# Will this change to a Trainium2 kernel pass its check?

The kernel runs 3 model parts in a row (beit, qwen317, starcoder3) on the 8 cores of one Trainium2 chip. It is written with Tile and Bass and kept as a source tree under src/, which a build step joins into one file. The check builds it, runs it in the instruction-level simulator with the race detector on, and compares the outputs with a reference. The source before the change passes.

## The change

~~~diff
--- a/src/beit/mix.py
+++ b/src/beit/mix.py
@@ -1,10 +1,10 @@
 from src.beit.config import DH, HEADS, TILES
-from src.beit.scores import READ
+from src.beit.scores import READ, done
 from src.common import turn
-from src.common.core import ALU
+from src.common.core import ALU, BF
 from src.common.order import after
 def turn_head(k, n, head):
-    k.pe.wait_ge(k.s[f"r{head}"], 2 * (READ + n + 1))
+    k.pe.wait_ge(k.s[f"r{head}"], done(n))
     turn.transposes(k, 2 * n + head, k["p"][:, n % 2, head, :], TILES)
     turn.copy_out(k, 2 * n + head, k["pt"][:, head, :], TILES, act=head == 1)
 def emit(k, n):
@@ -12,16 +12,19 @@
     pe.wait_ge(k.s["r2"], 2 * (READ + n))
     for head in range(HEADS):
         pe.wait_ge(k.s["tb"], 2 * n + head + 1)
+        e = slice(head * DH, head * DH + DH)
         for r in range(TILES):
-            i = pe.matmul(k.ps[2][:, head * 128 : head * 128 + 128], k["v"][:, r, head * 128 : head * 128 + 128], k["pt"][:, head, r * 128 : r * 128 + 128],
-                          start=r == 0, stop=r == TILES - 1, skip_group_check=True)
+            i = pe.matmul(k.ps[2][:, e], k["pt"][:, head, r * 128 : r * 128 + 128], k["v"][:, r, e], start=r == 0, stop=r == TILES - 1, skip_group_check=True)
     i.then_inc(k.s["a.av"], 1)
-    for head in range(HEADS):
-        mine, ones = (slice(0, DH), slice(DH, 128)) if head == 0 else (slice(DH, 128), slice(0, DH))
-        c = slice(head * 128, head * 128 + 128)
-        after(v.reciprocal(out=k["rec"][mine, 0:128], in_=k.ps[2][ones, c]), k.s["a.av"], n + 1).then_inc(dv, 1)
-    for head in range(HEADS):
-        mine = slice(0, DH) if head == 0 else slice(DH, 128)
-        i = v.tensor_tensor(out=k["mixT"][mine, n % 2, :], in0=k.ps[2][mine, head * 128 : head * 128 + 128], in1=k["rec"][mine, 0:128], op=ALU.mult)
-        after(i, dv, 4 * n + head + 1).then_inc(dv, 1)
+    v.wait_ge(k.s["r0"], done(n))
+    after(v.reciprocal(out=k["rcp"][:, n % 2, :], in_=k["psum"][:, n % 2, :]), k.s["r1"], done(n)).then_inc(dv, 1)
+    v.wait_ge(k.s["a.av"], n + 1)
+    wide = k["rcp"][:, n % 2, :].unsqueeze(2).to_broadcast([128, HEADS, DH])
+    out, ps = (t.rearrange("p (h d) -> p h d", h=HEADS) for t in (k["mixn"][:, n % 2, :], k.ps[2][:, 0:128]))
+    after(v.tensor_tensor(out=out, in0=ps, in1=wide, op=ALU.mult), dv, 2 * n + 1).then_inc(dv, 1)
+def flip(k, n):
+    k.pe.wait_ge(k.s["a.dv"], 2 * n + 2)
+    out = k.ps[2][:].bitcast(BF)[:, 512:640]
+    k.pe.transpose(out, k["mixn"][:, n % 2, :], k["ident"][:]).then_inc(k.s["a.t1"], 1)
+    after(k.act.copy(out=k["mixT"][:, n % 2, :], in_=out), k.s["a.t1"], n + 1).then_inc(k.s["a.me"], 1)
 
--- a/src/beit/oproj.py
+++ b/src/beit/oproj.py
@@ -4,7 +4,7 @@
 def emit(k, n):
     if n == 0:
         stream.need(k, W_O)
-    k.pe.wait_ge(k.s["a.dv"], 4 * n + 4)
+    k.pe.wait_ge(k.s["a.me"], n + 1)
     for h in range(2):
         i = k.pe.matmul(k.ps[2][:, h * 512 : h * 512 + 512], k["mixT"][:, n % 2, :], k["b_wo"][:, h * 512 : h * 512 + 512], start=True, stop=True)
     i.then_inc(k.s["a.op"], 1)
--- a/src/beit/plan.py
+++ b/src/beit/plan.py
@@ -4,14 +4,14 @@
 WEIGHTS = [("b_wqkv", (128, KT, 384), BF), ("b_wo", (128, 1024), BF), ("b_wup", (128, KT, HID), BF), ("b_wdn", (128, KH, 1024), BF)]
 OWNED = [("xo", (128, TILES, 128), BF), ("xb", (128, TILES, 128), F32), ("y0", (128, TILES, 128), BF), ("bl", (128, 128), F32), ("bm", (128, 128), F32)]
 ATTEND = [
-    ("x80", (OWN, 1024), BF), ("xn", (OWN, 1024), BF), ("hs0", (128, KT, OWN), BF), ("hc", (128, KT, T), BF), ("v", (128, TILES, 256), BF),
+    ("x80", (OWN, 1024), BF), ("xn", (OWN, 1024), BF), ("hs0", (128, KT, OWN), BF), ("hc", (128, KT, T), BF), ("v", (128, TILES, 128), BF),
     ("qT", (128, T), BF), ("kT", (128, T), BF), ("pb", (128, HEADS, 1152), BF), ("pt", (128, HEADS, T), BF),
-    ("rec", (128, 128), F32), ("mixT", (128, 2, 128), BF), ("nmax", (128, 2, HEADS), F32),
+    ("psum", (128, 2, HEADS), F32), ("rcp", (128, 2, HEADS), F32), ("mixn", (128, 2, 128), BF), ("mixT", (128, 2, 128), BF), ("nmax", (128, 2, HEADS), F32),
     ("st80", (OWN, 12), F32), ("mv80", (OWN, 2), F32), ("ve80", (OWN, 1), F32), ("rs80", (OWN, 1), F32),
 ]
 FFN = [("fc", (128, 2, KT, 128), BF), ("hid", (128, 2, HID), BF), ("hidT", (128, 2, KH, 128), BF)]
 ARRIVE = [("hr", (128, 2, 8, KT // 2 * OWN), BF)]
-SEMS = ("c.x", "c.xo", "c.pb", "l.dve", "l.pool", "l.pe", "l.act", "q.pe", "q.dve", "q.act", "a.sc", "a.mx", "a.av", "a.dv", "a.op", "o.pl")
+SEMS = ("c.x", "c.xo", "c.pb", "l.dve", "l.pool", "l.pe", "l.act", "q.pe", "q.dve", "q.act", "a.sc", "a.mx", "a.av", "a.dv", "a.t1", "a.me", "a.op", "o.pl")
 FAR = ("x.h0", "x.h1") + tuple(f"x.s{n}" for n in range(TILES)) + tuple(f"x.g{n}" for n in range(TILES)) + ("x.y0",)
 def place(k):
     arena.place(k, WEIGHTS, arena.WA, arena.WB)
--- a/src/beit/qkv.py
+++ b/src/beit/qkv.py
@@ -36,9 +36,7 @@
                           start=False, stop=kt == KT - 1, skip_group_check=True)
         if t >= 3:
             i.then_inc(k.s["q.pe"], 1)
-    dst = k["v"][:].rearrange("p i (a d) -> p i a d", d=64)[:, :, 0:4:3, :]
-    src = k.ps[2][:, 0:640].rearrange("p (i a d) -> p i a d", a=2, d=64)
-    k.act.wait_ge(k.s["c.dve"], 12)
-    after(k.act.copy(out=dst[:, 0:4], in_=src[:, 0:4]), k.s["q.pe"], 3).then_inc(k.s["r2"], 1)
-    after(k.dve.tensor_copy(out=dst[:, 4], in_=src[:, 4]), k.s["q.pe"], 4).then_inc(k.s["r2"], 1)
+    dst, src = k["v"][:].rearrange("p i e -> p (i e)"), k.ps[2]
+    after(k.act.copy(out=dst[:, 0:512], in_=src[:, 0:512]), k.s["q.pe"], 3).then_inc(k.s["r2"], 1)
+    after(k.dve.tensor_copy(out=dst[:, 512:640], in_=src[:, 512:640]), k.s["q.pe"], 4).then_inc(k.s["r2"], 1)
 
--- a/src/beit/scores.py
+++ b/src/beit/scores.py
@@ -1,8 +1,8 @@
-from src.beit.config import DH, HEADS, ORDER, T
+from src.beit.config import DH, ORDER, T
 from src.common.core import ACTF, ALU, AX
 from src.common.order import after
 READ = 2
-def emit(k, n, head):
+def matmul(k, n, head):
     pe, ps, i = k.pe, k.ps[head], ORDER[n]
     e = slice(head * DH, head * DH + DH)
     pe.wait_ge(k.s[f"r{head}"], 2 * (READ + n))
@@ -16,8 +16,11 @@
         pe.matmul(ps[:, a:b], k["qT"][e, i * 128 : i * 128 + 128], k["kT"][e, a:b], start=True, stop=False)
         last = pe.matmul(ps[:, a:b], k["anti"][:], k["pb"][:, head, at + a : at + b], start=False, stop=True)
     last.then_inc(k.s["a.sc"], 1)
+def soft(k, n, head):
     s, m = 2 * n + head, k["nmax"][:, n % 2, head : head + 1]
-    after(k.dve.tensor_reduce(out=m, in_=ps[:, 0:T], axis=AX.X, op=ALU.max, negate=True), k.s["a.sc"], s + 1).then_inc(k.s["a.mx"], 1)
-    i = k.act.activation(out=k["p"][:, n % 2, head, :], in_=ps[:, 0:T], func=ACTF.Exp, bias=m, scale=1.0)
+    after(k.dve.tensor_reduce(out=m, in_=k.ps[head][:, 0:T], axis=AX.X, op=ALU.max, negate=True), k.s["a.sc"], s + 1).then_inc(k.s["a.mx"], 1)
+    i = k.act.activation(out=k["p"][:, n % 2, head, :], in_=k.ps[head][:, 0:T], func=ACTF.Exp, bias=m, scale=1.0, accum_out=k["psum"][:, n % 2, head : head + 1])
     after(i, k.s["a.mx"], s + 1).then_inc(k.s[f"r{head}"], 2)
+def done(n):
+    return 2 * (READ + n + 1)
 
--- a/src/common/consts.py
+++ b/src/common/consts.py
@@ -2,16 +2,15 @@
 from src.common.order import after
 MASKED = -(2.0**100)
 SEMS = ("c.dve", "c.pool")
-DVE_ALL, POOL_ALL = 15, 4
 TABLE = [
     ("ident", (128, 128), BF), ("anti", (128, 128), BF), ("mask", (128, 128), BF), ("same", (128, 16), F32), ("mean8", (128, 128), F32),
-    ("spread", (8, 128), BF), ("ones", (1, 512), BF), ("ones32", (1, 128), F32), ("eps6", (1, 3), F32), ("eps5", (1, 3), F32), ("mhalf", (128, 4), F32), ("ones128", (128, 128), BF),
+    ("spread", (8, 128), BF), ("ones", (1, 512), BF), ("ones32", (1, 128), F32), ("eps6", (1, 3), F32), ("eps5", (1, 3), F32), ("mhalf", (128, 4), F32),
 ]
 def emit(k):
     v, g, dv, pl = k.dve, k.pool, k.s["c.dve"], k.s["c.pool"]
     fills = [(k["ident"][:], 0.0), (k["anti"][:], 0.0), (k["mask"][:], 0.0), (k["spread"][:], 0.0), (k["ones"][:], 1.0), (k["ones32"][:], 1.0),
              (k["mhalf"][:], -0.5), (k["eps6"][:], 0.0), (k["eps6"][:, 1:2], 1e-6), (k["eps5"][:], 0.0), (k["eps5"][:, 1:2], 1e-5),
-             (k["v"][:, :, 64:192], 1.0), (k["ones128"][:], 1.0)]
+             ]
     for n, (ap, value) in enumerate(fills):
         i = v.memset(ap, value)
         (after(i, dv, n) if n in (8, 10) else i).then_inc(dv, 1)
@@ -22,5 +21,5 @@
         after(g.affine_select(out=t, in_=t, compare_op=op, fill=fill, base=base, pattern=pattern, channel_multiplier=1), dv, n + 1).then_inc(pl, 1)
     after(v.tensor_reduce(out=k["same"][:], in_=k["ident"][:].rearrange("p (c t) -> p t c", t=16), axis=AX.X, op=ALU.add), pl, 1).then_inc(dv, 1)
     wide = k["same"][:].unsqueeze(1).to_broadcast([128, 8, 16])
-    after(v.tensor_scalar(out=k["mean8"][:].rearrange("p (c t) -> p c t", t=16), in0=wide, scalar1=0.125, scalar2=None, op0=ALU.mult), dv, 14).then_inc(dv, 1)
+    after(v.tensor_scalar(out=k["mean8"][:].rearrange("p (c t) -> p c t", t=16), in0=wide, scalar1=0.125, scalar2=None, op0=ALU.mult), dv, 12).then_inc(dv, 1)
 
--- a/src/qwen317/mix.py
+++ b/src/qwen317/mix.py
@@ -2,10 +2,16 @@
 from src.common.core import ALU
 from src.common.order import after
 from src.qwen317.config import HEADS
-def emit(k, j, gs, v, g):
+def divide(k, j, gs):
+    v, pn, n = k.dve, k.s["n.pn"], 128 * (j + 1)
+    sem, value = groups.free(gs)
+    after(v.reciprocal(out=k["qrc"][:, j, :], in_=k["qsum"][:, j, :]), k.s[sem], value + 2).then_inc(pn, 1)
+    for h in range(HEADS):
+        i = v.tensor_scalar(out=k["qp"][:, j, h, 0:n], in0=k["qp"][:, j, h, 0:n], scalar1=k["qrc"][:, j, h : h + 1], scalar2=None, op0=ALU.mult)
+        after(i, pn, 3 * j + 1).then_inc(pn, 1)
+def emit(k, j, v, g):
     pe, n = k.pe, j + 1
-    sem, value = groups.free(gs)
-    pe.wait_ge(k.s[sem], value + 2)
+    pe.wait_ge(k.s["n.pn"], 3 * j + 3)
     pe.wait_ge(k.s["tb"], v)
     out = k.ps[3][:].bitcast(k["qp"].dtype)[:, 0 : n * 256]
     for r in range(n):
@@ -17,12 +23,9 @@
     groups.begin(k, g)
     pe.wait_ge(k.s["tb"], v + 1)
     ps = groups.pair(k, g)
-    for at, lhs in ((0, lambda r: k["qv"][:, r, :]), (512, lambda r: k["ones128"][:])):
-        for r in range(n):
-            i = pe.matmul(ps[:, at : at + 256], lhs(r), k["qpt"][:, r * 256 : r * 256 + 256], start=r == 0, stop=r == n - 1)
+    for r in range(n):
+        i = pe.matmul(ps[:, 0:256], k["qraw"][:, r, 384:512], k["qpt"][:, r * 256 : r * 256 + 256], start=r == 0, stop=r == n - 1)
     i.then_inc(k.s["mm"], 1)
-    sem, value = groups.free(g)
-    after(k.dve.reciprocal(out=k["qrec"][:], in_=ps[:, 512:768]), k.s["mm"], g + 1).then_inc(k.s[sem], 1)
-    i = k.dve.tensor_tensor(out=k["qmixT"][:, j, :], in0=ps[:, 0:256], in1=k["qrec"][:], op=ALU.mult)
-    after(i, k.s[sem], value + 1).then_inc(k.s[sem], 1)
+    sem, _ = groups.free(g)
+    after(k.dve.tensor_copy(out=k["qmixT"][:, j, :], in_=ps[:, 0:256]), k.s["mm"], g + 1).then_inc(k.s[sem], 2)
 
--- a/src/qwen317/plan.py
+++ b/src/qwen317/plan.py
@@ -1,15 +1,15 @@
 from src.common import arena
 from src.common.core import BF, F32
 from src.qwen317.config import CHUNKS, HALF, HEADS, HID, KH, KT
-TABLES = [("cos", (128, CHUNKS, 64), BF), ("sin", (128, CHUNKS, 64), BF), ("rot1", (128, CHUNKS, 2, 128), F32), ("rot2", (128, CHUNKS, 2, 128), F32)]
+TABLES = [("cos", (128, CHUNKS, 64), BF), ("sin", (128, CHUNKS, 64), BF), ("rot1", (128, CHUNKS, 384), BF), ("rot2", (128, CHUNKS, 384), BF)]
 OWNED = [("qx2", (128, CHUNKS, 256), F32), ("y1", (128, CHUNKS, 256), BF)]
 ATTEND = [
-    ("qraw", (128, 512), F32), ("qa", (128, 384), F32), ("qb", (128, 384), F32), ("qrow", (128, 384), BF), ("qkT", (128, CHUNKS, 3, 128), BF),
-    ("qv", (128, CHUNKS, 128), BF), ("qpt", (128, 512), BF), ("qmixT", (128, 2, 256), BF),
-    ("qsq", (128, 128), BF), ("qss", (128, CHUNKS, 4), F32), ("qrs", (128, CHUNKS, 4), F32), ("qsc", (128, CHUNKS, 2), F32), ("qnm", (128, CHUNKS, 2), F32), ("qbi", (128, CHUNKS, 2), F32),
+    ("qraw", (128, CHUNKS, 512), BF), ("qa", (128, CHUNKS, 384), BF), ("qb", (128, CHUNKS, 384), BF), ("qrow", (128, CHUNKS, 384), BF), ("qkT", (128, CHUNKS, 3, 128), BF),
+    ("qpt", (128, 512), BF), ("qmixT", (128, 2, 256), BF),
+    ("qsq", (128, 3, 128), BF), ("qsum", (128, CHUNKS, 2), F32), ("qrc", (128, CHUNKS, 2), F32), ("qss", (128, CHUNKS, 4), F32), ("qrs", (128, CHUNKS, 4), F32), ("qsc", (128, CHUNKS, 2), F32), ("qnm", (128, CHUNKS, 2), F32), ("qbi", (128, CHUNKS, 2), F32),
 ]
 FFN = [("qc0", (128, KT, 128), BF), ("qc1", (128, KT, 128), BF), ("qhid", (128, 2, HALF), BF), ("qhidT", (128, 2, KH, 128), BF)]
-SEMS = ("n.cs", "n.rot", "n.act", "n.dv", "n.pl", "n.ex", "n.hid")
+SEMS = ("n.cs", "n.rot", "n.act", "n.dv", "n.pl", "n.ex", "n.pn")
 FAR = ("x.q0", "x.q1", "x.qs0", "x.qs1", "x.qf0", "x.qf1", "x.y1")
 def place(k):
     arena.place(k, ATTEND, arena.WC, arena.WD)
@@ -18,7 +18,6 @@
     arena.place(k, [("q_wdn", (128, KH, 2048), BF)], arena.WA, arena.WB)
     at = arena.place(k, FFN, arena.LIVE + 8 * arena.KIB, arena.END)
     arena.place(k, [("qsil", (128, 2, HALF), F32)], at, arena.END)
-    arena.place(k, [("qrec", (128, 256), F32)], at, arena.END)
     arena.place(k, [("qp", (128, CHUNKS, HEADS, 256), BF)], arena.RSX + 14 * arena.KIB, arena.PART)
     arena.place(k, [(f"qr{j}", (128, 8, 256), BF) for j in range(CHUNKS)], arena.AGX + 10 * arena.KIB, arena.RSX)
     for j, at in ((0, 0), (1, 10)):
--- a/src/qwen317/qkv.py
+++ b/src/qwen317/qkv.py
@@ -3,7 +3,7 @@
 from src.common.order import after
 from src.qwen317.config import DH, EPS, KT, SCALE
 from src.qwen317.plan import W_QKV
-DV, PL = 6, 7
+DV = 7
 def matmul(k, j, g, w):
     unfold.emit(k, k[f"qc{j}"][:], k[f"qr{j}"][:], KT, f"x.q{j}", 16)
     groups.begin(k, g)
@@ -15,46 +15,29 @@
 def rotate(k, j, g):
     v, p, dv, pl, act = k.dve, k.pool, k.s["n.dv"], k.s["n.pl"], k.s["n.act"]
     sem, value = groups.free(g)
-    d0, p0, a0 = DV * j, PL * j, 3 * j
-    if j:
-        k.act.wait_ge(pl, p0)
-        k.act.wait_ge(dv, d0)
-    after(k.act.copy(out=k["qraw"][:], in_=groups.pair(k, g)[:, 0:512]), k.s["mm"], g + 1).then_inc(k.s[sem], 2)
+    d0, a0, ps = DV * j, 4 * j, groups.pair(k, g)
+    raw, qa, qb = k["qraw"][:, j, :], k["qa"][:, j, :], k["qb"][:, j, :]
+    after(k.act.copy(out=raw, in_=ps[:, 0:512]), k.s["mm"], g + 1).then_inc(act, 1)
     for h in range(3):
-        i = k.act.activation(out=k["qsq"][:], in_=k["qraw"][:, h * DH : h * DH + DH], func=ACTF.Square, accum_out=k["qss"][:, j, h : h + 1])
-        after(i, k.s[sem], value + 2) if h == 0 else after(i, act, a0 + h)
-        i.then_inc(act, 1)
-    raw = k["qraw"][:, 0:384].rearrange("p (h s d) -> p h s d", h=3, s=2)
-    qa, qb = (k[t][:].rearrange("p (h s d) -> p h s d", h=3, s=2) for t in ("qa", "qb"))
-    r1, r2 = (k[r][:, j].rearrange("p q (s d) -> p q s d", s=2) for r in ("rot1", "rot2"))
+        i = k.act.activation(out=k["qsq"][:, h, :], in_=ps[:, h * DH : h * DH + DH], func=ACTF.Square, accum_out=k["qss"][:, j, h : h + 1])
+        (after(i, act, a0 + 1) if h == 0 else i).then_inc(*((k.s[sem], 2) if h == 2 else (act, 1)))
     if j == 0:
-        v.wait_ge(k.s["n.rot"], 10)
-    two = [128, 2, 64]
-    wide = k["rot1"][:, j, 0, :].unsqueeze(1).to_broadcast([128, 2, 128])
-    flat = lambda t: k[t][:, 0:256].rearrange("p (h d) -> p h d", h=2)
-    after(v.tensor_tensor(out=flat("qa"), in0=flat("qraw"), in1=wide, op=ALU.mult), k.s[sem], value + 2).then_inc(dv, 1)
+        v.wait_ge(k.s["n.rot"], 18)
+    halves = lambda t: t.rearrange("p (h s d) -> p h s d", h=3, s=2)
+    r2 = k["rot2"][:, j, :].rearrange("p (h s d) -> p h s d", h=3, s=2)
+    after(v.tensor_tensor(out=qa, in0=raw[:, 0:384], in1=k["rot1"][:, j, :], op=ALU.mult), act, a0 + 1).then_inc(dv, 1)
     for s in range(2):
-        v.tensor_tensor(out=qb[:, 0:2, s, :], in0=raw[:, 0:2, 1 - s, :], in1=r2[:, 0, s, :].unsqueeze(1).to_broadcast(two), op=ALU.mult).then_inc(dv, 1)
-    if j:
-        v.wait_ge(k.s["tp"], TURN_ROWS[0] + 1)
-    after(v.tensor_tensor(out=k["qrow"][:, 0:256], in0=k["qa"][:, 0:256], in1=k["qb"][:, 0:256], op=ALU.add), dv, d0 + 3).then_inc(dv, 1)
-    p.wait_ge(k.s[sem], value + 2)
-    p.tensor_tensor(out=k["qa"][:, 256:384], in0=k["qraw"][:, 256:384], in1=k["rot1"][:, j, 1, :], op=ALU.mult).then_inc(pl, 1)
-    for s in range(2):
-        p.tensor_tensor(out=qb[:, 2, s, :], in0=raw[:, 2, 1 - s, :], in1=r2[:, 1, s, :], op=ALU.mult).then_inc(pl, 1)
-    after(p.tensor_tensor(out=k["qa"][:, 256:384], in0=k["qa"][:, 256:384], in1=k["qb"][:, 256:384], op=ALU.add), pl, p0 + 3).then_inc(pl, 1)
-    p.tensor_copy(out=k["qv"][:, j, :], in_=k["qraw"][:, 384:512]).then_inc(pl, 1)
+        v.tensor_tensor(out=halves(qb)[:, :, s, :], in0=halves(raw[:, 0:384])[:, :, 1 - s, :], in1=r2[:, :, s, :], op=ALU.mult).then_inc(dv, 1)
     i = v.tensor_scalar(out=k["qss"][:, j, 0:3], in0=k["qss"][:, j, 0:3], scalar1=1.0 / DH, scalar2=EPS, op0=ALU.mult, op1=ALU.add)
-    after(i, act, a0 + 3).then_inc(dv, 1)
-    after(p.tensor_tensor(out=k["qrs"][:, j, 0:3], in0=k["qss"][:, j, 0:3], in1=k["mhalf"][:, 0:3], op=ALU.pow), dv, d0 + 5).then_inc(pl, 1)
-    if j:
-        p.wait_ge(k.s["tp"], TURN_ROWS[0] + 1)
-    i = p.tensor_scalar(out=k["qrow"][:, 256:384], in0=k["qa"][:, 256:384], scalar1=k["qrs"][:, j, 2:3], scalar2=None, op0=ALU.mult)
-    after(i, pl, p0 + 6).then_inc(pl, 1)
-    after(v.tensor_scalar(out=k["qsc"][:, j, :], in0=k["qrs"][:, j, 0:2], scalar1=SCALE, scalar2=None, op0=ALU.mult), pl, p0 + 6).then_inc(dv, 1)
+    after(i, k.s[sem], value + 2).then_inc(dv, 1)
+    after(p.tensor_tensor(out=k["qrs"][:, j, 0:3], in0=k["qss"][:, j, 0:3], in1=k["mhalf"][:, 0:3], op=ALU.pow), dv, d0 + 4).then_inc(pl, 1)
+    after(v.tensor_tensor(out=k["qrow"][:, j, :], in0=qa, in1=qb, op=ALU.add), dv, d0 + 3).then_inc(dv, 1)
+    v.wait_ge(pl, j + 1)
+    row = k["qrow"][:, j, 256:384]
+    after(v.tensor_scalar(out=row, in0=row, scalar1=k["qrs"][:, j, 2:3], scalar2=None, op0=ALU.mult), dv, d0 + 5).then_inc(dv, 1)
+    v.tensor_scalar(out=k["qsc"][:, j, :], in0=k["qrs"][:, j, 0:2], scalar1=SCALE, scalar2=None, op0=ALU.mult).then_inc(dv, 1)
 def turn_rows(k, j, v):
-    k.pe.wait_ge(k.s["n.dv"], DV * j + 4)
-    k.pe.wait_ge(k.s["n.pl"], PL * j + 7)
-    turn.emit(k, v, k["qkT"][:, j].rearrange("p h t -> p (h t)"), k["qrow"][:], 3)
+    k.pe.wait_ge(k.s["n.dv"], DV * j + 6)
+    turn.emit(k, v, k["qkT"][:, j].rearrange("p h t -> p (h t)"), k["qrow"][:, j, :], 3)
 TURN_ROWS = (15, 16)
 
--- a/src/qwen317/scores.py
+++ b/src/qwen317/scores.py
@@ -17,6 +17,7 @@
     after(k.dve.tensor_tensor(out=k["qbi"][:, j, :], in0=k["qnm"][:, j, :], in1=k["qsc"][:, j, :], op=ALU.mult), k.s["n.ex"], 2 * j + 1).then_inc(k.s["n.ex"], 1)
     sem, _ = groups.free(g)
     for h in range(HEADS):
-        i = k.act.activation(out=k["qp"][:, j, h, 0:n], in_=ps[:, h * 256 : h * 256 + n], func=ACTF.Exp, bias=k["qbi"][:, j, h : h + 1], scale=k["qsc"][:, j, h : h + 1])
+        i = k.act.activation(out=k["qp"][:, j, h, 0:n], in_=ps[:, h * 256 : h * 256 + n], func=ACTF.Exp, bias=k["qbi"][:, j, h : h + 1], scale=k["qsc"][:, j, h : h + 1],
+                             accum_out=k["qsum"][:, j, h : h + 1])
         after(i, k.s["n.ex"], 2 * j + 2).then_inc(k.s[sem], 1)
 
--- a/src/qwen317/tables.py
+++ b/src/qwen317/tables.py
@@ -7,13 +7,15 @@
     g, rot = k.pool, k.s["n.rot"]
     g.wait_ge(k.s["n.cs"], 32)
     g.wait_ge(k.s["c.act"], 1)
-    gain = k["gqk"][:].rearrange("p (q s d) -> p q s d", q=2, s=2)
     for j in range(CHUNKS):
-        r1, r2 = (k[r][:, j].rearrange("p q (s d) -> p q s d", s=2) for r in ("rot1", "rot2"))
-        cos, sin = (k[c][:, j, :].unsqueeze(1).to_broadcast([128, 2, 64]) for c in ("cos", "sin"))
-        for s in range(2):
-            g.tensor_tensor(out=r1[:, :, s, :], in0=gain[:, :, s, :], in1=cos, op=ALU.mult).then_inc(rot, 1)
-            g.tensor_tensor(out=r2[:, :, s, :], in0=gain[:, :, 1 - s, :], in1=sin, op=ALU.mult).then_inc(rot, 1)
-        g.wait_ge(rot, 5 * j + 4)
+        r1, r2 = (k[r][:, j, :].rearrange("p (h s d) -> p h s d", h=3, s=2) for r in ("rot1", "rot2"))
+        for heads, at in (((0, 2), 0), ((2, 3), 128)):
+            n = heads[1] - heads[0]
+            cos, sin = (k[c][:, j, :].unsqueeze(1).to_broadcast([128, n, 64]) for c in ("cos", "sin"))
+            for s in range(2):
+                gain = lambda half: k["gqk"][:, at + half * 64 : at + half * 64 + 64].unsqueeze(1).to_broadcast([128, n, 64])
+                g.tensor_tensor(out=r1[:, slice(*heads), s, :], in0=gain(s), in1=cos, op=ALU.mult).then_inc(rot, 1)
+                g.tensor_tensor(out=r2[:, slice(*heads), s, :], in0=gain(1 - s), in1=sin, op=ALU.mult).then_inc(rot, 1)
+        g.wait_ge(rot, 9 * j + 8)
         g.tensor_scalar(out=r2[:, :, 0, :], in0=r2[:, :, 0, :], scalar1=-1.0, scalar2=None, op0=ALU.mult).then_inc(rot, 1)
 
--- a/src/schedule.py
+++ b/src/schedule.py
@@ -34,16 +34,27 @@
     for name, count in arrived + sent:
         k.pool.wait_ge(k.s[name], 16 * count)
 def beit_layer(k):
-    scores.emit(k, 0, 0)
-    scores.emit(k, 0, 1)
+    for head in range(2):
+        scores.matmul(k, 0, head)
+        scores.soft(k, 0, head)
     k.pe.wait_ge(k.s["c.act"], 1)
     for n in range(5):
-        for head in range(2):
-            if n < 4:
-                scores.emit(k, n + 1, head)
-            mix.turn_head(k, n, head)
+        if n < 4:
+            scores.matmul(k, n + 1, 0)
+        if n:
+            mix.flip(k, n - 1)
+        if n < 4:
+            scores.soft(k, n + 1, 0)
+        mix.turn_head(k, n, 0)
+        if n:
+            oproj.emit(k, n - 1)
+        mix.turn_head(k, n, 1)
+        if n < 4:
+            scores.matmul(k, n + 1, 1)
+            scores.soft(k, n + 1, 1)
         mix.emit(k, n)
-        oproj.emit(k, n)
+    mix.flip(k, 4)
+    oproj.emit(k, 4)
     for n in range(5):
         unit_mid(k, n, n, 1 + n // 2)
     up.emit(k, 0, 0)
@@ -81,10 +92,12 @@
         q_qkv.turn_rows(k, j, q_qkv.TURN_ROWS[j])
     q_scores.emit(k, 0, 12, q_qkv.TURN_ROWS[0])
     q_scores.emit(k, 1, 13, q_qkv.TURN_ROWS[1])
-    q_mix.emit(k, 0, 12, 17, 14)
+    q_mix.divide(k, 0, 12)
+    q_mix.emit(k, 0, 17, 14)
     q_oproj.emit(k, 0, 0, 14, 15, 10)
     q_oproj.emit(k, 0, 1, 14, 16, 11)
-    q_mix.emit(k, 1, 13, 18, 17)
+    q_mix.divide(k, 1, 13)
+    q_mix.emit(k, 1, 18, 17)
     q_oproj.emit(k, 1, 0, 17, 18, 12)
     q_oproj.emit(k, 1, 1, 17, 19, 13)
     for j, (u, sends) in enumerate(((10, 5), (11, 4))):
~~~

## Review

The change reorders the attention phases of both layers, so program order on each engine and the semaphore counts both have to be followed. In which order does src/schedule.py before the change emit the phases of beit_layer, and which steps stand before it?

~~~text
$ cat -n src/schedule.py | sed -n '1,80p'
1	from src import setup
2	from src.beit import ln_in, mid, mix, oproj, out, plan as beit, qkv, scores, down, up
3	from src.common import arena, stream, vectors
4	from src.qwen317 import down as q_down, gate_up, ln_in as q_in, mid as q_mid, mix as q_mix, oproj as q_oproj, out as q_out
5	from src.qwen317 import plan as qwen, qkv as q_qkv, scores as q_scores, tables
6	from src.starcoder3 import down as s_down, ln_in as s_in, out as s_out, plan as star, up as s_up
7	def run(k):
8	    nc = k.nc
9	    with arena.slab(nc):
10	        setup.place(k)
11	        setup.semaphores(k)
12	        with k.tc.tile_critical(name="stack"):
13	            body(k)
14	        for n, name in enumerate(("y0", "y1", "y2")):
15	            nc.sync.dma_start(out=k.outs[n][:, :], in_=k.dram[name][:, :])
16	def body(k):
17	    setup.loads(k)
18	    first = stream.issue(k, 0, beit.loads(k) + qwen.loads(k))
19	    first = stream.issue(k, first, qwen.loads_ffn(k, [("a.op", 5), ("hs0", 16), ("hs1", 16)], [("mm", 10)]))
20	    stream.issue(k, first, star.loads(k, [("mm", 20)], [("mm", 24)]))
21	    setup.constants(k)
22	    ln_in.emit(k)
23	    ln_in.unfold(k)
24	    qkv.open_rows(k)
25	    qkv.emit(k)
26	    vectors.head_gains(k)
27	    mid.prepare(k)
28	    tables.emit(k)
29	    beit_layer(k)
30	    qwen_layer(k)
31	    star_layer(k)
32	    arrived = [("x.y0", 5), ("x.y1", 4), ("x.y2", 6)]
33	    sent = [("ys", 15), ("hs0", 7), ("hs1", 6)] + [(f"ls{n}", 6) for n in range(4)]
34	    for name, count in arrived + sent:
35	        k.pool.wait_ge(k.s[name], 16 * count)
36	def beit_layer(k):
37	    scores.emit(k, 0, 0)
38	    scores.emit(k, 0, 1)
39	    k.pe.wait_ge(k.s["c.act"], 1)
40	    for n in range(5):
41	        for head in range(2):
42	            if n < 4:
43	                scores.emit(k, n + 1, head)
44	            mix.turn_head(k, n, head)
45	        mix.emit(k, n)
46	        oproj.emit(k, n)
47	    for n in range(5):
48	        unit_mid(k, n, n, 1 + n // 2)
49	    up.emit(k, 0, 0)
50	    up.emit(k, 1, 1)
51	    up.turn_hidden(k, 0, 0, 10)
52	    down.emit(k, 0, 2, 10, 5)
53	    up.turn_hidden(k, 1, 1, 11)
54	    down.emit(k, 1, 3, 11, 6)
55	    up.emit(k, 2, 4)
56	    up.emit(k, 3, 5)
57	    up.turn_hidden(k, 2, 4, 12)
58	    down.emit(k, 2, 6, 12, 7)
59	    up.turn_hidden(k, 3, 5, 13)
60	    down.emit(k, 3, 7, 13, 8)
61	    up.emit(k, 4, 8)
62	    up.turn_hidden(k, 4, 8, 14)
63	    down.emit(k, 4, 9, 14, 9)
64	    for j, (u, sends) in enumerate(((5, 3), (6, 4))):
65	        out.total(k, j, u, True)
66	        out.collect(k, j, u)
67	        q_in.stats(k, j, u)
68	        q_in.mean(k, j, u)
69	        q_in.gather(k, j, u, sends)
70	    for n in range(2, 5):
71	        out.total(k, n, 5 + n, False)
72	        out.collect(k, n, 5 + n)
73	def unit_mid(k, n, u, sends):
74	    mid.total(k, n, u)
75	    mid.mean(k, n, u)
76	    mid.gather(k, n, u, sends)
77	def qwen_layer(k):
78	    for j in range(2):
79	        q_qkv.matmul(k, j, 10 + j, 5 + j)
80	        q_qkv.rotate(k, j, 10 + j)
~~~

The lines show beit_layer emitting scores, turn_head, mix and oproj per n, and tables.emit ahead of it; those before line 36 hold the imports, run with the placing and semaphores, and body with the loads, constants, ln_in, qkv, the table steps, the calls of the three layers and the closing Pool waits. Where in src/ do users of the touched names stand: the tiles that move or vanish, the semaphores that change their counts, and the constants semaphores?

~~~text
$ grep -rnE 'ones128|qrec|"rec"|"qv"|"q(raw|row|sum|ss|p)"|DVE_ALL|POOL_ALL|"c\.(dve|pool|act)"|"a\.(dv|av|op|t1|me)"|n\.(rot|act|dv|pl|hid|ex|pn)"|gqk|"v"\]|"ident"' src
src/qwen317/mix.py:10:    out = k.ps[3][:].bitcast(k["qp"].dtype)[:, 0 : n * 256]
src/qwen317/mix.py:14:            i = pe.transpose(out[:, at : at + 128], k["qp"][:, j, h, r * 128 : r * 128 + 128], k["ident"][:])
src/qwen317/mix.py:20:    for at, lhs in ((0, lambda r: k["qv"][:, r, :]), (512, lambda r: k["ones128"][:])):
src/qwen317/mix.py:25:    after(k.dve.reciprocal(out=k["qrec"][:], in_=ps[:, 512:768]), k.s["mm"], g + 1).then_inc(k.s[sem], 1)
src/qwen317/mix.py:26:    i = k.dve.tensor_tensor(out=k["qmixT"][:, j, :], in0=ps[:, 0:256], in1=k["qrec"][:], op=ALU.mult)
src/qwen317/tables.py:7:    g, rot = k.pool, k.s["n.rot"]
src/qwen317/tables.py:9:    g.wait_ge(k.s["c.act"], 1)
src/qwen317/tables.py:10:    gain = k["gqk"][:].rearrange("p (q s d) -> p q s d", q=2, s=2)
src/qwen317/plan.py:7:    ("qraw", (128, 512), F32), ("qa", (128, 384), F32), ("qb", (128, 384), F32), ("qrow", (128, 384), BF), ("qkT", (128, CHUNKS, 3, 128), BF),
src/qwen317/plan.py:8:    ("qv", (128, CHUNKS, 128), BF), ("qpt", (128, 512), BF), ("qmixT", (128, 2, 256), BF),
src/qwen317/plan.py:9:    ("qsq", (128, 128), BF), ("qss", (128, CHUNKS, 4), F32), ("qrs", (128, CHUNKS, 4), F32), ("qsc", (128, CHUNKS, 2), F32), ("qnm", (128, CHUNKS, 2), F32), ("qbi", (128, CHUNKS, 2), F32),
src/qwen317/plan.py:12:SEMS = ("n.cs", "n.rot", "n.act", "n.dv", "n.pl", "n.ex", "n.hid")
src/qwen317/plan.py:21:    arena.place(k, [("qrec", (128, 256), F32)], at, arena.END)
src/qwen317/plan.py:22:    arena.place(k, [("qp", (128, CHUNKS, HEADS, 256), BF)], arena.RSX + 14 * arena.KIB, arena.PART)
src/qwen317/scores.py:13:        i = pe.matmul(ps[:, h * 256 + 128 * j : h * 256 + n], k["ident"][:], k["mask"][:], start=False, stop=True, skip_group_check=True)
src/qwen317/scores.py:16:    after(k.dve.tensor_reduce(out=k["qnm"][:, j, :], in_=s, axis=AX.X, op=ALU.max, negate=True), k.s["mm"], g + 1).then_inc(k.s["n.ex"], 1)
src/qwen317/scores.py:17:    after(k.dve.tensor_tensor(out=k["qbi"][:, j, :], in0=k["qnm"][:, j, :], in1=k["qsc"][:, j, :], op=ALU.mult), k.s["n.ex"], 2 * j + 1).then_inc(k.s["n.ex"], 1)
src/qwen317/scores.py:20:        i = k.act.activation(out=k["qp"][:, j, h, 0:n], in_=ps[:, h * 256 : h * 256 + n], func=ACTF.Exp, bias=k["qbi"][:, j, h : h + 1], scale=k["qsc"][:, j, h : h + 1])
src/qwen317/scores.py:21:        after(i, k.s["n.ex"], 2 * j + 2).then_inc(k.s[sem], 1)
src/qwen317/qkv.py:16:    v, p, dv, pl, act = k.dve, k.pool, k.s["n.dv"], k.s["n.pl"], k.s["n.act"]
src/qwen317/qkv.py:22:    after(k.act.copy(out=k["qraw"][:], in_=groups.pair(k, g)[:, 0:512]), k.s["mm"], g + 1).then_inc(k.s[sem], 2)
src/qwen317/qkv.py:24:        i = k.act.activation(out=k["qsq"][:], in_=k["qraw"][:, h * DH : h * DH + DH], func=ACTF.Square, accum_out=k["qss"][:, j, h : h + 1])
src/qwen317/qkv.py:27:    raw = k["qraw"][:, 0:384].rearrange("p (h s d) -> p h s d", h=3, s=2)
src/qwen317/qkv.py:31:        v.wait_ge(k.s["n.rot"], 10)
src/qwen317/qkv.py:35:    after(v.tensor_tensor(out=flat("qa"), in0=flat("qraw"), in1=wide, op=ALU.mult), k.s[sem], value + 2).then_inc(dv, 1)
src/qwen317/qkv.py:40:    after(v.tensor_tensor(out=k["qrow"][:, 0:256], in0=k["qa"][:, 0:256], in1=k["qb"][:, 0:256], op=ALU.add), dv, d0 + 3).then_inc(dv, 1)
src/qwen317/qkv.py:42:    p.tensor_tensor(out=k["qa"][:, 256:384], in0=k["qraw"][:, 256:384], in1=k["rot1"][:, j, 1, :], op=ALU.mult).then_inc(pl, 1)
src/qwen317/qkv.py:46:    p.tensor_copy(out=k["qv"][:, j, :], in_=k["qraw"][:, 384:512]).then_inc(pl, 1)
src/qwen317/qkv.py:47:    i = v.tensor_scalar(out=k["qss"][:, j, 0:3], in0=k["qss"][:, j, 0:3], scalar1=1.0 / DH, scalar2=EPS, op0=ALU.mult, op1=ALU.add)
src/qwen317/qkv.py:49:    after(p.tensor_tensor(out=k["qrs"][:, j, 0:3], in0=k["qss"][:, j, 0:3], in1=k["mhalf"][:, 0:3], op=ALU.pow), dv, d0 + 5).then_inc(pl, 1)
src/qwen317/qkv.py:52:    i = p.tensor_scalar(out=k["qrow"][:, 256:384], in0=k["qa"][:, 256:384], scalar1=k["qrs"][:, j, 2:3], scalar2=None, op0=ALU.mult)
src/qwen317/qkv.py:56:    k.pe.wait_ge(k.s["n.dv"], DV * j + 4)
src/qwen317/qkv.py:57:    k.pe.wait_ge(k.s["n.pl"], PL * j + 7)
src/qwen317/qkv.py:58:    turn.emit(k, v, k["qkT"][:, j].rearrange("p h t -> p (h t)"), k["qrow"][:], 3)
src/schedule.py:19:    first = stream.issue(k, first, qwen.loads_ffn(k, [("a.op", 5), ("hs0", 16), ("hs1", 16)], [("mm", 10)]))
src/schedule.py:39:    k.pe.wait_ge(k.s["c.act"], 1)
src/common/turn.py:7:        i = k.pe.transpose(out[:, b * 128 : b * 128 + 128], src[:, b * 128 : b * 128 + 128], k["ident"][:])
src/common/consts.py:4:SEMS = ("c.dve", "c.pool")
src/common/consts.py:5:DVE_ALL, POOL_ALL = 15, 4
src/common/consts.py:7:    ("ident", (128, 128), BF), ("anti", (128, 128), BF), ("mask", (128, 128), BF), ("same", (128, 16), F32), ("mean8", (128, 128), F32),
(68 lines in all)
~~~

That list is cut at 40 of 68 lines; it shows users in src/qwen317, src/schedule.py and two files of src/common, and no file of src/beit. Which lines in src/ use the constants counters, DVE_ALL, POOL_ALL, the attention counters, the tb, tp and r2 counters, gqk, n.pl, n.hid and the arena borders?

~~~text
$ grep -rnE 'DVE_ALL|POOL_ALL|"c\.(dve|pool|act)|"a\.(dv|av|op)"|n\.(pl|hid)|"gqk"|"ones128"|"r2"|s\["t[bp]"\]|arena\.place|ps\[2\]' src
src/starcoder3/down.py:9:    k.pe.wait_ge(k.s["tb"], v + 1)
src/starcoder3/plan.py:6:    arena.place(k, [("s_wup", (128, KT, HID), BF)], arena.WB, arena.WD)
src/starcoder3/plan.py:7:    arena.place(k, [("s_wdn", (128, 6, 3072), BF)], arena.WD, arena.OWN)
src/starcoder3/plan.py:8:    arena.place(k, [(f"sr{j}", (128, 8, 384), BF) for j in range(CHUNKS)], arena.AGX, arena.RSX)
src/starcoder3/plan.py:9:    arena.place(k, [(f"ss{j}", (128, 8, 384), BF) for j in range(CHUNKS)], arena.RSX + 4 * arena.KIB, arena.PART)
src/starcoder3/plan.py:10:    arena.place(k, [(f"sc{j}", (128, KT, 128), BF) for j in range(CHUNKS)], arena.LIVE, arena.LIVE + 12 * arena.KIB)
src/starcoder3/plan.py:11:    arena.place(k, [("y2", (128, CHUNKS, 384), BF), ("shid", (128, CHUNKS, 2, 384), BF)], arena.WA, arena.WB)
src/qwen317/down.py:9:    k.pe.wait_ge(k.s["tb"], v + 1)
src/qwen317/mix.py:9:    pe.wait_ge(k.s["tb"], v)
src/qwen317/mix.py:15:    i.then_inc(k.s["tp"], 1)
src/qwen317/mix.py:18:    pe.wait_ge(k.s["tb"], v + 1)
src/qwen317/mix.py:20:    for at, lhs in ((0, lambda r: k["qv"][:, r, :]), (512, lambda r: k["ones128"][:])):
src/qwen317/tables.py:9:    g.wait_ge(k.s["c.act"], 1)
src/qwen317/tables.py:10:    gain = k["gqk"][:].rearrange("p (q s d) -> p q s d", q=2, s=2)
src/qwen317/plan.py:12:SEMS = ("n.cs", "n.rot", "n.act", "n.dv", "n.pl", "n.ex", "n.hid")
src/qwen317/plan.py:15:    arena.place(k, ATTEND, arena.WC, arena.WD)
src/qwen317/plan.py:16:    arena.place(k, [("q_wqkv", (128, KT, 512), BF), ("q_wo", (128, HEADS, 2048), BF)], arena.WB, arena.WC)
src/qwen317/plan.py:17:    arena.place(k, [("q_wg", (128, KT, HID), BF), ("q_wu", (128, KT, HID), BF)], arena.WD, arena.OWN)
src/qwen317/plan.py:18:    arena.place(k, [("q_wdn", (128, KH, 2048), BF)], arena.WA, arena.WB)
src/qwen317/plan.py:19:    at = arena.place(k, FFN, arena.LIVE + 8 * arena.KIB, arena.END)
src/qwen317/plan.py:20:    arena.place(k, [("qsil", (128, 2, HALF), F32)], at, arena.END)
src/qwen317/plan.py:21:    arena.place(k, [("qrec", (128, 256), F32)], at, arena.END)
src/qwen317/plan.py:22:    arena.place(k, [("qp", (128, CHUNKS, HEADS, 256), BF)], arena.RSX + 14 * arena.KIB, arena.PART)
src/qwen317/plan.py:23:    arena.place(k, [(f"qr{j}", (128, 8, 256), BF) for j in range(CHUNKS)], arena.AGX + 10 * arena.KIB, arena.RSX)
src/qwen317/plan.py:25:        arena.place(k, [(f"qs{j}", (128, 8, 256), BF)], arena.RSX + at * arena.KIB, arena.PART)
src/qwen317/scores.py:8:    pe.wait_ge(k.s["tb"], v + 1)
src/qwen317/qkv.py:16:    v, p, dv, pl, act = k.dve, k.pool, k.s["n.dv"], k.s["n.pl"], k.s["n.act"]
src/qwen317/qkv.py:39:        v.wait_ge(k.s["tp"], TURN_ROWS[0] + 1)
src/qwen317/qkv.py:51:        p.wait_ge(k.s["tp"], TURN_ROWS[0] + 1)
src/qwen317/qkv.py:57:    k.pe.wait_ge(k.s["n.pl"], PL * j + 7)
src/schedule.py:19:    first = stream.issue(k, first, qwen.loads_ffn(k, [("a.op", 5), ("hs0", 16), ("hs1", 16)], [("mm", 10)]))
src/schedule.py:39:    k.pe.wait_ge(k.s["c.act"], 1)
src/common/turn.py:4:    k.pe.wait_ge(k.s["tb"], v)
src/common/turn.py:8:    i.then_inc(k.s["tp"], 1)
src/common/turn.py:12:    after(i, k.s["tp"], v + 1).then_inc(k.s["tb"], 1)
src/common/order.py:2:RING = ("r0", "r1", "r2")
src/common/consts.py:4:SEMS = ("c.dve", "c.pool")
src/common/consts.py:5:DVE_ALL, POOL_ALL = 15, 4
src/common/consts.py:8:    ("spread", (8, 128), BF), ("ones", (1, 512), BF), ("ones32", (1, 128), F32), ("eps6", (1, 3), F32), ("eps5", (1, 3), F32), ("mhalf", (128, 4), F32), ("ones128", (128, 128), BF),
src/common/consts.py:11:    v, g, dv, pl = k.dve, k.pool, k.s["c.dve"], k.s["c.pool"]
(82 lines in all)
~~~

The counters are named in the layers, but the 40-line cut (82 in all) hides src/beit. One count stands out: in the changed rotate, ACT adds three to n.act per chunk, while the waits use 4*j+1. Does any other line in src/ name n.act, n.pl, n.dv, n.hid, DVE_ALL, POOL_ALL or c.dve?

~~~text
$ grep -rnE 'n\.act|n\.pl|n\.dv|n\.hid|DVE_ALL|POOL_ALL|c\.dve|c\.pool|ones128' src
src/qwen317/mix.py:20:    for at, lhs in ((0, lambda r: k["qv"][:, r, :]), (512, lambda r: k["ones128"][:])):
src/qwen317/plan.py:12:SEMS = ("n.cs", "n.rot", "n.act", "n.dv", "n.pl", "n.ex", "n.hid")
src/qwen317/qkv.py:16:    v, p, dv, pl, act = k.dve, k.pool, k.s["n.dv"], k.s["n.pl"], k.s["n.act"]
src/qwen317/qkv.py:56:    k.pe.wait_ge(k.s["n.dv"], DV * j + 4)
src/qwen317/qkv.py:57:    k.pe.wait_ge(k.s["n.pl"], PL * j + 7)
src/common/consts.py:4:SEMS = ("c.dve", "c.pool")
src/common/consts.py:5:DVE_ALL, POOL_ALL = 15, 4
src/common/consts.py:8:    ("spread", (8, 128), BF), ("ones", (1, 512), BF), ("ones32", (1, 128), F32), ("eps6", (1, 3), F32), ("eps5", (1, 3), F32), ("mhalf", (128, 4), F32), ("ones128", (128, 128), BF),
src/common/consts.py:11:    v, g, dv, pl = k.dve, k.pool, k.s["c.dve"], k.s["c.pool"]
src/common/consts.py:14:             (k["v"][:, :, 64:192], 1.0), (k["ones128"][:], 1.0)]
src/common/vectors.py:35:    k.pe.wait_ge(k.s["c.pool"], 1)
src/common/vectors.py:43:    k.pe.wait_ge(k.s["c.pool"], 4)
src/beit/scores.py:13:        pe.wait_ge(k.s["c.pool"], 2)
src/beit/qkv.py:41:    k.act.wait_ge(k.s["c.dve"], 12)
src/setup.py:12:    qwen.place(k)
~~~

Does the helper after in src/common/order.py attach exactly the given value as a wait, and does it or anything in that file add to a semaphore by itself?

~~~text
$ cat -n src/common/order.py | sed -n '1,60p'
1	GE = "sem-ge"
2	RING = ("r0", "r1", "r2")
3	PARTS = 4
4	SHARED = RING + ("mm", "tp", "tb", "uf", "ow.pe", "ow.dv", "ow.pl") + tuple(f"ls{n}" for n in range(PARTS)) + ("hs0", "hs1")
5	def alloc(k, names):
6	    for n in names:
7	        k.s[n] = k.tc.alloc_semaphore(n.replace(".", "_"))
8	def alloc_far(k, names):
9	    for n in names:
10	        k.s[n] = k.tc.alloc_semaphore(n.replace(".", "_"), fresh=True)
11	def after(inst, sem, value):
12	    inst.wait_op(sem, value, GE)
13	    return inst
~~~

The grep before names n.act in src/qwen317/plan.py line 12 and qkv.py line 16 alone, and after sets one wait. Before any rounding, Qwen's ATTEND grows by 800 bytes (qrow 768, qsq 512, qsum and qrc 32, less qv 512). Where does the arena put WA to OWN and LIVE?

~~~text
$ grep -rnE . src/common/arena.py
1:from concourse import mybir
2:from src.common.core import BF, F32
3:KIB = 1024
4:CONST = 16512
5:WA = CONST + 18 * KIB
6:WB = WA + 24 * KIB
7:WC = WB + 24 * KIB
8:WD = WC + 12 * KIB
9:OWN = WD + 48 * KIB
10:AGX = OWN + 15 * KIB
11:RSX = AGX + 18 * KIB
12:PART = RSX + 16 * KIB
13:LIVE = PART + 8 * KIB
14:END = CONST + 207 * KIB
15:def size(shape, dtype):
16:    n = 4 if dtype == F32 else 2
17:    for d in shape[1:]:
18:        n *= d
19:    return n
20:def place(k, table, at, limit):
21:    for name, shape, dtype in table:
22:        k.t[name] = k.nc.alloc_sbuf_tensor_at(name, list(shape), dtype, offset=at)
23:        at += -(-size(shape, dtype) // 32) * 32
24:        assert at <= limit, (name, at, limit)
25:    return at
26:def banks(k):
27:    k.ps = [k.nc.alloc_psum_tensor(f"pair{p}", [128, 1024], F32) for p in range(4)]
28:def turn_bank(k, n):
29:    return k.ps[3][:].bitcast(BF)[:, 0:n]
30:def own_bank(k, a, b):
31:    return k.ps[3][:, 512 + a : 512 + b]
32:def own_rows(k, a, b):
33:    return k.ps[3][:].bitcast(BF)[:, 1024 + a : 1024 + b]
34:def slab(nc):
35:    return nc.sbuf_tensor("arena", [128, END - CONST], mybir.dt.uint8)
~~~

The arena gives WC to WD 12 KiB; Qwen's new ATTEND, 32-byte rounded, sums to 11232 bytes (8192 through qkT, 2048, 768, 224), so it fits; beit's place is not shown there. Which semaphore does groups.free return, and could groups.begin or free add to n.act?

~~~text
$ grep -rnE . src/common/groups.py
1:from src.common.order import RING, after
2:USED = 7
3:def pair(k, g):
4:    return k.ps[g % 3]
5:def free(g):
6:    return RING[g % 3], 2 * (USED + g // 3)
7:def begin(k, g):
8:    sem, value = free(g)
9:    k.pe.wait_ge(k.s[sem], value)
10:def tokens(k, outs, lhs, rhs, kt, first=True):
11:    for i in range(kt):
12:        for n, out in enumerate(outs):
13:            last = k.pe.matmul(out, lhs(i), rhs(i, n), start=first and i == 0, stop=i == kt - 1)
14:    last.then_inc(k.s["mm"], 1)
15:def add_row(k, out, row):
16:    k.pe.matmul(out, k["ones"][:, 0:128], row, start=True, stop=False)
~~~

groups.free returns r0, r1 or r2 and the file adds nothing to n.act, so chunk 1 can bring n.act to 3 plus 1, below its wait of 5. An earlier beit failure could still come first. What does src/beit/oproj.py add to r2 after its read of pair 2?

~~~text
$ grep -rnE . src/beit/oproj.py
1:from src.beit.plan import W_O
2:from src.beit.scores import READ
3:from src.common import parts, stream
4:def emit(k, n):
5:    if n == 0:
6:        stream.need(k, W_O)
7:    k.pe.wait_ge(k.s["a.dv"], 4 * n + 4)
8:    for h in range(2):
9:        i = k.pe.matmul(k.ps[2][:, h * 512 : h * 512 + 512], k["mixT"][:, n % 2, :], k["b_wo"][:, h * 512 : h * 512 + 512], start=True, stop=True)
10:    i.then_inc(k.s["a.op"], 1)
11:    parts.pack(k, k.ps[2], ("a.op", n + 1), "r2", n)
12:    parts.send(k, ("r2", 2 * (READ + n + 1)), n, k[f"bs{n}"][:], f"x.s{n}")
~~~

src/beit/oproj.py hands its read of pair 2 to parts.pack with a.op n+1 and r2, and its send waits for 2*(READ+n+1), but the increments stand in another file. Which engines does src/common/parts.py use for pack and send, and how much does each add to r2?

~~~text
$ grep -rnE . src/common/parts.py
1:from src.common import exchange
2:from src.common.core import BF
3:from src.common.order import PARTS, after
4:TABLE = [("part", (128, PARTS, 1024), BF)]
5:def pack(k, ps, ready, release, q):
6:    for eng, copy, a in ((k.act, k.act.copy, 0), (k.dve, k.dve.tensor_copy, 512)):
7:        if q >= PARTS:
8:            eng.wait_ge(k.s[f"ls{q % PARTS}"], 16 * (q // PARTS))
9:        i = copy(out=k["part"][:, q % PARTS, a : a + 512], in_=ps[:, a : a + 512])
10:        after(i, k.s[ready[0]], ready[1]).then_inc(k.s[release], 1)
11:def send(k, filled, q, slots, recv):
12:    k.pool.wait_ge(k.s[filled[0]], filled[1])
13:    exchange.scatter(k, slots, k["part"][:, q % PARTS, :], recv, f"ls{q % PARTS}")
~~~

parts.pack adds one on ACT and one on DVE to r2, each behind a.op n+1, and send waits on Pool, adding nothing to r2 itself; so the next mix waits for both readers. Which borders and bases does src/beit/plan.py give its tiles, and what else is placed near them?

~~~text
$ cat -n src/beit/plan.py | sed -n '1,45p'
1	from src.beit.config import HEADS, HID, KH, KT, OWN, T, TILES
2	from src.common import arena, vectors
3	from src.common.core import BF, F32
4	WEIGHTS = [("b_wqkv", (128, KT, 384), BF), ("b_wo", (128, 1024), BF), ("b_wup", (128, KT, HID), BF), ("b_wdn", (128, KH, 1024), BF)]
5	OWNED = [("xo", (128, TILES, 128), BF), ("xb", (128, TILES, 128), F32), ("y0", (128, TILES, 128), BF), ("bl", (128, 128), F32), ("bm", (128, 128), F32)]
6	ATTEND = [
7	    ("x80", (OWN, 1024), BF), ("xn", (OWN, 1024), BF), ("hs0", (128, KT, OWN), BF), ("hc", (128, KT, T), BF), ("v", (128, TILES, 256), BF),
8	    ("qT", (128, T), BF), ("kT", (128, T), BF), ("pb", (128, HEADS, 1152), BF), ("pt", (128, HEADS, T), BF),
9	    ("rec", (128, 128), F32), ("mixT", (128, 2, 128), BF), ("nmax", (128, 2, HEADS), F32),
10	    ("st80", (OWN, 12), F32), ("mv80", (OWN, 2), F32), ("ve80", (OWN, 1), F32), ("rs80", (OWN, 1), F32),
11	]
12	FFN = [("fc", (128, 2, KT, 128), BF), ("hid", (128, 2, HID), BF), ("hidT", (128, 2, KH, 128), BF)]
13	ARRIVE = [("hr", (128, 2, 8, KT // 2 * OWN), BF)]
14	SEMS = ("c.x", "c.xo", "c.pb", "l.dve", "l.pool", "l.pe", "l.act", "q.pe", "q.dve", "q.act", "a.sc", "a.mx", "a.av", "a.dv", "a.op", "o.pl")
15	FAR = ("x.h0", "x.h1") + tuple(f"x.s{n}" for n in range(TILES)) + tuple(f"x.g{n}" for n in range(TILES)) + ("x.y0",)
16	def place(k):
17	    arena.place(k, WEIGHTS, arena.WA, arena.WB)
18	    arena.place(k, ARRIVE, arena.AGX, arena.RSX)
19	    arena.place(k, [(f"fr{n}", (128, 8, 128), BF) for n in range(TILES)], arena.AGX, arena.RSX)
20	    arena.place(k, [(f"bs{n}", (128, 8, 128), BF) for n in range(TILES)], arena.RSX, arena.PART)
21	    at = arena.place(k, ATTEND, arena.WD, arena.OWN)
22	    arena.place(k, [("p", (128, 2, HEADS, T), BF)], at, arena.OWN)
23	    arena.place(k, [("vecs", (8, vectors.WIDTH), BF)], at, arena.OWN)
24	    arena.place(k, FFN, arena.LIVE, arena.END)
25	def loads(k):
26	    i, out = k.ins, []
27	    for n, name in enumerate(("q", "k", "v")):
28	        out.append((k["b_wqkv"][:, :, n * 128 : n * 128 + 128], i["beit_w_" + name].rearrange("(k p) n -> p k n", p=128), None))
29	    out.append((k["b_wo"][:], i["beit_w_o"][:, :], None))
30	    up, down = i["beit_w_up"].rearrange("(k p) n -> p k n", p=128), i["beit_w_down"].rearrange("(k p) n -> p k n", p=128)
31	    out += [(k["b_wup"][:, a : a + 4, :], up[:, a : a + 4, :], None) for a in (0, 4)]
32	    return out + [(k["b_wdn"][:, :, a : a + 512], down[:, :, a : a + 512], None) for a in (0, 512)]
33	W_QKV, W_O, W_UP, W_DN, W_END = (0, 1, 2), 3, (4, 5), (6, 7), 8
~~~

src/beit/plan.py puts ATTEND from WD with p and vecs both at its end, an old overlap whose base falls by 1216 bytes (v gives up 1280 and rec 512; mixn 512, psum 32 and rcp 32 come). How does src/beit/qkv.py fill pair 2 ahead of the new v copies?

~~~text
$ cat -n src/beit/qkv.py | sed -n '1,45p'
1	from src.beit.config import CUT, KT, SCALE, T, TILES
2	from src.beit.plan import W_QKV
3	from src.common import stream
4	from src.common.order import after
5	def open_rows(k):
6	    k.pe.wait_ge(k.s["c.row"], 16 * 7)
7	    for n, row in enumerate(("row_beit_b_q", "row_beit_b_k")):
8	        k.pe.wait_ge(k.s[f"r{n}"], 2)
9	        for a, b, at in ((0, CUT, 0), (CUT, T, 512)):
10	            k.pe.matmul(k.ps[n][:, at : at + b - a], k[row][:], k["ones"][:, 0 : b - a], start=True, stop=False)
11	    k.pe.wait_ge(k.s["r2"], 2)
12	    row = k["row_beit_b_v"][:].unsqueeze(1)
13	    k.pe.matmul(k.ps[2][:, 0:512], k["ones"][:, 0:128], row.to_broadcast([1, 4, 128]), start=True, stop=False, skip_group_check=True)
14	    k.pe.matmul(k.ps[2][:, 512:640], k["ones"][:, 0:128], k["row_beit_b_v"][:], start=True, stop=False, skip_group_check=True)
15	def unfolded(kt):
16	    return ("q.act", kt // 4 + 1) if kt % 4 == 2 else ("q.dve", kt - (kt + 1) // 4 + 1)
17	def emit(k):
18	    pe = k.pe
19	    for load in W_QKV[0:2]:
20	        stream.need(k, load)
21	    for kt in range(KT):
22	        sem, value = unfolded(kt)
23	        pe.wait_ge(k.s[sem], value)
24	        for n in range(2):
25	            for a, b, at in ((0, CUT, 0), (CUT, T, 512)):
26	                i = pe.matmul(k.ps[n][:, at : at + b - a], k["b_wqkv"][:, kt, n * 128 : n * 128 + 128], k["hc"][:, kt, a:b], start=False, stop=kt == KT - 1)
27	            if kt == KT - 1:
28	                i.then_inc(k.s["q.pe"], 1)
29	    for n, (a, b, at) in enumerate(((0, CUT, 0), (CUT, T, 512))):
30	        after(k.act.mul(k["qT"][:, a:b], k.ps[0][:, at : at + b - a], SCALE), k.s["q.pe"], 1).then_inc(k.s["r0"], 1)
31	        after(k.dve.tensor_copy(out=k["kT"][:, a:b], in_=k.ps[1][:, at : at + b - a]), k.s["q.pe"], 2).then_inc(k.s["r1"], 1)
32	    stream.need(k, W_QKV[2])
33	    for t in range(TILES):
34	        for kt in range(KT):
35	            i = pe.matmul(k.ps[2][:, t * 128 : t * 128 + 128], k["hc"][:, kt, t * 128 : t * 128 + 128], k["b_wqkv"][:, kt, 256:384],
36	                          start=False, stop=kt == KT - 1, skip_group_check=True)
37	        if t >= 3:
38	            i.then_inc(k.s["q.pe"], 1)
39	    dst = k["v"][:].rearrange("p i (a d) -> p i a d", d=64)[:, :, 0:4:3, :]
40	    src = k.ps[2][:, 0:640].rearrange("p (i a d) -> p i a d", a=2, d=64)
41	    k.act.wait_ge(k.s["c.dve"], 12)
42	    after(k.act.copy(out=dst[:, 0:4], in_=src[:, 0:4]), k.s["q.pe"], 3).then_inc(k.s["r2"], 1)
43	    after(k.dve.tensor_copy(out=dst[:, 4], in_=src[:, 4]), k.s["q.pe"], 4).then_inc(k.s["r2"], 1)
~~~

src/beit/qkv.py fills pair 2 as five blocks of 128 with q.pe at t of 3 and 4, the layout of the new copies. In src/common/turn.py, which engine copies each head, and on which counts do transposes and copy_out wait?

~~~text
$ cat -n src/common/turn.py | sed -n '1,30p'
1	from src.common import arena
2	from src.common.order import after
3	def transposes(k, v, src, blocks):
4	    k.pe.wait_ge(k.s["tb"], v)
5	    out = arena.turn_bank(k, blocks * 128)
6	    for b in range(blocks):
7	        i = k.pe.transpose(out[:, b * 128 : b * 128 + 128], src[:, b * 128 : b * 128 + 128], k["ident"][:])
8	    i.then_inc(k.s["tp"], 1)
9	def copy_out(k, v, dst, blocks, act=False):
10	    out = arena.turn_bank(k, blocks * 128)
11	    i = k.act.copy(out=dst, in_=out) if act else k.dve.tensor_copy(out=dst, in_=out)
12	    after(i, k.s["tp"], v + 1).then_inc(k.s["tb"], 1)
13	def emit(k, v, dst, src, blocks):
14	    transposes(k, v, src, blocks)
15	    copy_out(k, v, dst, blocks)
~~~

turn.py lines 4-12 answer: transposes waits for tb v, copy_out takes ACT or DVE behind tp v+1 and adds one to tb. The function exchange.scatter, which send in parts.py calls, was not read. Does the check confirm the n.act shortfall at chunk 1?

## Verdict

1. The change gives beit softmax sums on ACT, a natural-layout mix and a later flip, and gives Qwen bf16 rows kept per chunk.
2. Beit pair 2: oproj waits for a.me behind the flip copy; parts.py lines 6-10 add two to r2 before the next mix. ACT, DVE and PE order (turn.py, parts.py, printed diff) shows no cycle. Beit pair 2 is closed on those lines.
3. Memory: Qwen's ATTEND sums to 11232 bytes in the 12288 from WC to WD (arena.py lines 7-8); beit's ATTEND shrinks by 1216. Other tenants set up outside the printed plans stay open, weighed as unlikely.
4. n.rot reaches 18, n.dv grows by 7 per chunk, n.pl by 1; these match their waits. The dropped c.dve wait on ACT guarded the v fill; whether other readers leaned on it stays open, likely harmless.
5. n.act weighs most. Before, a0 was 3*j with three increments per chunk. Now the copy and squares 0 and 1 add three, while square 2 adds two to the ring counter instead; yet a0 is 4*j. For chunk 1, the copy brings n.act to 3+1 = 4, but square 0 on ACT and the first multiply on DVE wait for 4+1 = 5. The increments that could follow sit behind square 0 on ACT. The grep over src/ names n.act in plan.py and qkv.py alone; order.py and groups.py add nothing. ACT and DVE stop for ever: deadlock.

Forecast: deadlock.

## The check

~~~text
tile_stack_beit_qwen317_starcoder3.py: 44 modules, 1163 lines
E   concourse.bass_interp.DeadlockException: Deadlock detected!
Core 5 deadlocked waiting for Sem129 (mm), sem=12 is_ge 20 in I-308
Core 5 deadlocked waiting for Sem171 (n_dv), sem=7 is_ge 11 in I-1374
Core 5 deadlocked waiting for Sem170 (n_act), sem=4 is_ge 5 in I-1370
Core 5 deadlocked waiting for Sem171 (n_dv), sem=7 is_ge 13 in I-1380
Core 5 deadlocked waiting for Sem170 (n_act), sem=4 is_ge 5 in I-1367
(cores stuck: [0, 1, 2, 3, 4, 5, 6, 7]; every core's waits and its program are in check.log)
1 failed
~~~

## Finding the cause

The run stopped with n_act at 4 and a wait for 5 in I-1370 and I-1367, and n_dv at 7 with waits for 11 and 13, in the lines printed for core 5; all eight cores are listed as stuck. Do the changed lines of rotate add to n.act three times per chunk, and which lines wait on a0?

~~~text
$ cat -n src/qwen317/qkv.py | sed -n '1,45p'
1	from src.common import groups, stream, turn, unfold
2	from src.common.core import ACTF, ALU
3	from src.common.order import after
4	from src.qwen317.config import DH, EPS, KT, SCALE
5	from src.qwen317.plan import W_QKV
6	DV = 7
7	def matmul(k, j, g, w):
8	    unfold.emit(k, k[f"qc{j}"][:], k[f"qr{j}"][:], KT, f"x.q{j}", 16)
9	    groups.begin(k, g)
10	    if j == 0:
11	        for load in W_QKV:
12	            stream.need(k, load)
13	    k.pe.wait_ge(k.s["uf"], w + 1)
14	    groups.tokens(k, [groups.pair(k, g)[:, 0:512]], lambda kt: k[f"qc{j}"][:, kt, :], lambda kt, _: k["q_wqkv"][:, kt, :], KT)
15	def rotate(k, j, g):
16	    v, p, dv, pl, act = k.dve, k.pool, k.s["n.dv"], k.s["n.pl"], k.s["n.act"]
17	    sem, value = groups.free(g)
18	    d0, a0, ps = DV * j, 4 * j, groups.pair(k, g)
19	    raw, qa, qb = k["qraw"][:, j, :], k["qa"][:, j, :], k["qb"][:, j, :]
20	    after(k.act.copy(out=raw, in_=ps[:, 0:512]), k.s["mm"], g + 1).then_inc(act, 1)
21	    for h in range(3):
22	        i = k.act.activation(out=k["qsq"][:, h, :], in_=ps[:, h * DH : h * DH + DH], func=ACTF.Square, accum_out=k["qss"][:, j, h : h + 1])
23	        (after(i, act, a0 + 1) if h == 0 else i).then_inc(*((k.s[sem], 2) if h == 2 else (act, 1)))
24	    if j == 0:
25	        v.wait_ge(k.s["n.rot"], 18)
26	    halves = lambda t: t.rearrange("p (h s d) -> p h s d", h=3, s=2)
27	    r2 = k["rot2"][:, j, :].rearrange("p (h s d) -> p h s d", h=3, s=2)
28	    after(v.tensor_tensor(out=qa, in0=raw[:, 0:384], in1=k["rot1"][:, j, :], op=ALU.mult), act, a0 + 1).then_inc(dv, 1)
29	    for s in range(2):
30	        v.tensor_tensor(out=halves(qb)[:, :, s, :], in0=halves(raw[:, 0:384])[:, :, 1 - s, :], in1=r2[:, :, s, :], op=ALU.mult).then_inc(dv, 1)
31	    i = v.tensor_scalar(out=k["qss"][:, j, 0:3], in0=k["qss"][:, j, 0:3], scalar1=1.0 / DH, scalar2=EPS, op0=ALU.mult, op1=ALU.add)
32	    after(i, k.s[sem], value + 2).then_inc(dv, 1)
33	    after(p.tensor_tensor(out=k["qrs"][:, j, 0:3], in0=k["qss"][:, j, 0:3], in1=k["mhalf"][:, 0:3], op=ALU.pow), dv, d0 + 4).then_inc(pl, 1)
34	    after(v.tensor_tensor(out=k["qrow"][:, j, :], in0=qa, in1=qb, op=ALU.add), dv, d0 + 3).then_inc(dv, 1)
35	    v.wait_ge(pl, j + 1)
36	    row = k["qrow"][:, j, 256:384]
37	    after(v.tensor_scalar(out=row, in0=row, scalar1=k["qrs"][:, j, 2:3], scalar2=None, op0=ALU.mult), dv, d0 + 5).then_inc(dv, 1)
38	    v.tensor_scalar(out=k["qsc"][:, j, :], in0=k["qrs"][:, j, 0:2], scalar1=SCALE, scalar2=None, op0=ALU.mult).then_inc(dv, 1)
39	def turn_rows(k, j, v):
40	    k.pe.wait_ge(k.s["n.dv"], DV * j + 6)
41	    turn.emit(k, v, k["qkT"][:, j].rearrange("p h t -> p (h t)"), k["qrow"][:, j, :], 3)
42	TURN_ROWS = (15, 16)
~~~

Lines 20 and 23 answer: the copy and squares 0 and 1 add to n.act, three per chunk, while square 2 adds two to the ring counter; lines 23 and 28 wait for a0+1 with a0 of 4*j. Does a0 of 3*j on line 18 let chunk 1 proceed, and does the rest of the kernel then agree?

The message names n_act at 4 with waits for 5, and n_dv at 7 with waits for 11 and 13. In src/qwen317/qkv.py the copy on line 20 and squares 0 and 1 on line 23 each add one to n.act, three per chunk; square 2 adds two to r1 or r2. Line 18 of the change sets a0 to 4*j. At chunk 1 the copy brings the counter to 3+1 = 4, but square 0 on ACT (line 23) and the qa multiply on DVE (line 28) wait for 4+1 = 5. Square 0, which would add the fifth, waits for it itself. DVE stops at line 28, so n.dv stays at 7 and Pool's wait for 7+4 on line 33 and PE's for 7+6 on line 40 stay unmet.

~~~diff
--- a/src/qwen317/qkv.py
+++ b/src/qwen317/qkv.py
@@ -15,7 +15,7 @@
 def rotate(k, j, g):
     v, p, dv, pl, act = k.dve, k.pool, k.s["n.dv"], k.s["n.pl"], k.s["n.act"]
     sem, value = groups.free(g)
-    d0, a0, ps = DV * j, 4 * j, groups.pair(k, g)
+    d0, a0, ps = DV * j, 3 * j, groups.pair(k, g)
     raw, qa, qb = k["qraw"][:, j, :], k["qa"][:, j, :], k["qb"][:, j, :]
     after(k.act.copy(out=raw, in_=ps[:, 0:512]), k.s["mm"], g + 1).then_inc(act, 1)
     for h in range(3):
~~~

With a0 of 3*j, both waits of chunk 1 are for 3+1 = 4, which the copy reaches, so ACT and DVE should proceed and n.dv should reach 14. The kernel likely passes; the parts after this point were not reached in the failed run, so a later fault remains possible.

~~~text
tile_stack_beit_qwen317_starcoder3.py: 44 modules, 1163 lines
Relative error of output 0 in the simulator: 3.349e-03
Relative error of output 1 in the simulator: 4.796e-03
Relative error of output 2 in the simulator: 5.375e-03
1 passed
~~~

## Why

In src/qwen317/qkv.py, the changed rotate adds three to n.act per chunk: one for the copy into qraw, one each for squares 0 and 1. Square 2 adds two to the ring semaphore instead. The base a0 was set to 4*j, so at chunk 1 the copy brought n.act to 3+1 = 4 while square 0 on ACT and the qa multiply on DVE waited for 4+1 = 5. The run deadlocked with all eight cores stuck; the lines printed for core 5 show n_act at 4 and waits for 5. Replacing 4*j with 3*j was the sole edit, and the check then passed. In these runs, a base of three per chunk, equal to the increments per chunk, held before the change and after the repair, whereas a base of four against three increments stopped chunk 1.

Read before the verdict: src/schedule.py:1-80, src/common/order.py:1-60, src/beit/plan.py:1-45, src/beit/qkv.py:1-45, src/common/turn.py:1-30.
